# Will this change to a Trainium2 kernel pass its check?

The kernel runs 3 model parts in a row (gemma1b, dsv2, olmo1) on the 8 cores of one Trainium2 chip. It is written with Tile and Bass and kept as a source tree under src/, which a build step joins into one file. The check builds it, runs it in the instruction-level simulator with the race detector on, and compares the outputs with a reference. The source before the change passes.

## The change

~~~diff
--- a/src/common/exchange.py
+++ b/src/common/exchange.py
@@ -10,6 +10,7 @@
         trigger = pool.eng.remote_dma_broadcast_einops(out, in_, remote_sem=arrived, local_sem=read, **word)
         mark = Mark(arrived, trigger.ins.remote_sem_inc())
         mark.read = Mark(read, pool.eng.remote_dma_broadcast_local_sem_inc)
+        mark.ready = after
         self.all_read.append(mark.read)
         return mark
     def gather(self, out, in_, word, after=()):
--- a/src/dsv2/inputs.py
+++ b/src/dsv2/inputs.py
@@ -9,13 +9,13 @@
     k.m["dsv2_small"] = batch.mark()
 def _tiles(k, name):
     return k.ins[f"dsv2_{name}"].rearrange("(k p) c -> p k c", p=128)
-def load_attention(k, after=()):
-    sb, m, load = k.sb, k.m, k.stream.load
-    kv = _tiles(k, "w_kv")
-    m["d_wkv_raw"] = [load(sb["d_wkv_raw"][:, :, 0:128], kv[:, :, bass.ds((k.sp_pid // 2) * 128, 128)], after),
-                      load(sb["d_wkv_raw"][:, :, 128:192], kv[:, :, 512:576])]
-    m["d_wq_raw"] = load(sb["d_wq_raw"][:], _tiles(k, "w_q"))
-    m["d_lift_raw"] = load(sb["d_lift"][:], _tiles(k, "w_lift"))
+def load_kv(k, after=()):
+    kv, raw = _tiles(k, "w_kv"), k.sb["d_wkv_raw"]
+    k.m["d_wkv_raw"] = [k.stream.load(raw[:, :, 0:128], kv[:, :, bass.ds((k.sp_pid // 2) * 128, 128)], after),
+                        k.stream.load(raw[:, :, 128:192], kv[:, :, 512:576])]
+def load_queries(k, after=()):
+    k.m["d_wq_raw"] = k.stream.load(k.sb["d_wq_raw"][:], _tiles(k, "w_q"), after)
+    k.m["d_lift_raw"] = k.stream.load(k.sb["d_lift"][:], _tiles(k, "w_lift"))
 def load_wo(k, after=()):
     k.m["d_wo"] = k.stream.load(k.sb["d_wo"][:], _tiles(k, "w_o"), after)
 def load_up(k, name, part, after):
--- a/src/dsv2/plan.py
+++ b/src/dsv2/plan.py
@@ -10,13 +10,13 @@
         ("qn", [128, 2, 256], BF), ("q_raw", [128, 256], BF), ("q_rot", [128, 256], BF), ("d_t1", [128, 256], F32),
         ("d_t2", [128, 256], F32), ("d_cosT", [128, 256], BF), ("d_sinT", [128, 256], BF), ("d_mix_src", [128, 2, 256], BF),
         ("k_rot", [128, 256], BF), ("kn", [128, 2, 256], BF))
-    at = row("D", 0, ("lat_sq", [128, 4, 256], BF), ("lat_r", [128, 256], F32), ("d_v", [128, 2, 256], BF), ("d_prob", [128, 2, 384], F32),
-             ("d_probn", [128, 2, 384], BF), ("d_probT", [128, 2, 384], BF))
-    at = row("D", at, ("d_mix", [128, 8, 2, 256], BF), ("x2", [128, 2, 256], F32), ("xg_src", [128, 2, 256], BF), ("x2_sq", [128, 2, 256], BF),
-             ("xg", [128, 8, 2, 256], BF), ("r2", [128, 256], F32))
-    assert at <= 32768
-    row("D", 0, ("d_a", [128, 2, 256], F32), ("d_s", [128, 2, 256], BF), ("d_b", [128, 2, 256], BF), ("d_hid", [128, 6, 256], BF))
-    row("D", 10240, ("d_y_src0", [128, 8, 2, 48], BF), ("d_y_src1", [128, 8, 2, 208], BF))
+    row("D", 0, ("lat_sq", [128, 4, 256], BF), ("lat_r", [128, 256], F32), ("d_v", [128, 2, 256], BF), ("d_prob", [128, 2, 384], F32),
+        ("d_probn", [128, 2, 384], BF), ("d_probT", [128, 2, 384], BF), ("x2_sq", [128, 2, 256], BF))
+    row("D", 13312, ("d_mix", [128, 8, 2, 256], BF))
+    row("D", 25600, ("xg_src", [128, 2, 256], BF))
+    row("D", 27136, ("x2", [128, 2, 256], F32))
+    row("D", 0, ("xg", [128, 8, 2, 256], BF), ("r2", [128, 256], F32), ("d_a", [128, 2, 256], F32), ("d_s", [128, 2, 256], BF),
+        ("d_b", [128, 2, 256], BF), ("d_hid", [128, 6, 256], BF), ("d_y_src0", [128, 8, 2, 48], BF), ("d_y_src1", [128, 8, 2, 208], BF))
     row("D", 43712, ("d_y_dst0", [128, 8, 2, 48], BF), ("d_y_dst1", [128, 8, 2, 208], BF), ("y1b", [128, 2, 256], BF),
         ("y1_tok", [128, 2, 256], BF))
 
--- a/src/dsv2/rows.py
+++ b/src/dsv2/rows.py
@@ -7,5 +7,5 @@
     k.dve.wait(t)
     e = k.banks.free[bank] = copy(k.dve, sb["y1_tok"][:, m, :], k.banks.turn(bank, 128, 256))
     src = sb["y1_tok"][:, m, :].rearrange("p (i c) -> p i c", i=2)
-    k.m["y1_rows", m] = k.exchange.gather(k.out_rows[1][:, m, :, :, :], src, "R p i c -> S R p i c", after=[e])
+    k.m["y1_rows", m] = k.exchange.gather(k.out_rows[2][:, m, :, :, :], src, "R p i c -> S R p i c", after=[e])
 
--- a/src/gemma1b/finish.py
+++ b/src/gemma1b/finish.py
@@ -1,6 +1,6 @@
 from src.common.kit import ALU, F32
 from src.common.norms import squares, token_scale
-from src.common.ops import copy, tt, turn
+from src.common.ops import act_copy, tt, turn
 from src.gemma1b.config import GROUPS, KT
 from src.gemma1b.mlp import total
 from src.gemma1b.out import after_norm, own
@@ -9,25 +9,25 @@
     y, ready = total(k, g, bank)
     k.banks.free[bank], a = after_norm(k, g, y, ready, k.g["g_m2"], sum_bank)
     k.dve.wait(a)
-    k.m["y0b", g] = tt(k.dve, sb["y0b"][:, :, t], sb["yg"][:, :, t], sb["x1"][:, :, t], ALU.add)
+    k.m["y0b", g] = tt(k.dve, sb[f"y0b{g}"][:], sb["yg"][:, :, t], sb["x1"][:, :, t], ALU.add)
 def hand_over(k, bank):
     sb = k.sb
-    y, sq = sb["y0b"][:, :, own(0)], sb["nsq"][:, :, own(0)]
+    y, sq = sb["y0b0"][:], sb["nsq"][:, :, own(0)]
     k.m["yT"] = k.exchange.gather(sb["yT"][:], y, "R p k t -> S p R k t", after=[k.m["y0b", 0]])
     a = squares(k, y, k.m["y0b", 0], sq)
     ones = [sb["twos"][:] if kt < 7 else sb["ones"][:] for kt in range(KT)]
     a = token_scale(k, sq, [a, k.m["twos"]], sb.tiny("r_src", [128, 32], F32)[:], 2048, bank, ones)
     k.m["r"] = k.exchange.gather(sb["r"][:], sb["r_src"][:], "R p t -> S p R t", after=[a])
-def rows(k, banks):
-    sb = k.sb
-    k.pe.wait(k.m["y0b", 0], k.m["y0b", 1])
+def rows(k, g, banks):
+    sb, n = k.sb, GROUPS[g][1]
+    k.pe.wait(k.m["y0b", g])
     done = []
     for b, k0, k1 in ((banks[0], 0, 5), (banks[1], 5, 9)):
         k.pe.wait(k.banks.free[b])
         for kt in range(k0, k1):
-            t = turn(k, k.banks.turn(b, 48, 128, 128 * (kt - k0)), sb["y0b"][:, kt, :], k.c["ident"], mark=kt == k1 - 1)
-        k.dve.wait(t)
-        e = k.banks.free[b] = copy(k.dve, sb["y0_tok"][:, 128 * k0 : 128 * k1], k.banks.turn(b, 48, 128 * (k1 - k0)))
+            t = turn(k, k.banks.turn(b, n, 128, 128 * (kt - k0)), sb[f"y0b{g}"][:, kt, :], k.c["ident"], mark=kt == k1 - 1)
+        k.act.wait(t)
+        e = k.banks.free[b] = act_copy(k, sb[f"y0_tok{g}"][:, 128 * k0 : 128 * k1], k.banks.turn(b, n, 128 * (k1 - k0)))
         done.append(e)
-    k.m["y0_rows"] = k.exchange.gather(k.out_rows[0][:, :, :], sb["y0_tok"][:], "R p f -> S R p f", after=done)
+    k.m["y0_rows", g] = k.exchange.gather(k.out_rows[g][:, :, :], sb[f"y0_tok{g}"][:], "R p f -> S R p f", after=done)
 
--- a/src/gemma1b/plan.py
+++ b/src/gemma1b/plan.py
@@ -15,8 +15,9 @@
     assert at <= 32768
     at = row("D", 32768, ("xo", [128, 9, 48], BF), ("nsq", [128, 9, 48], BF), ("yg", [128, 9, 48], F32),
              ("x1", [128, 9, 48], F32), ("x1g", [128, 9, 48], F32), ("h_src0", [128, 9, 32], BF), ("h_src1", [128, 9, 16], BF),
-             ("y0b", [128, 9, 48], BF), ("y0_tok", [48, 1152], BF))
+             ("y0b0", [128, 9, 32], BF), ("y0b1", [128, 9, 16], BF), ("y0_tok0", [32, 1152], BF))
     assert at <= 43712
+    row("D", 29824, ("y0_tok1", [16, 1152], BF))
     at = row("D", 0, ("hT0", [128, 8, 9, 32], BF), ("hT1", [128, 8, 9, 16], BF), ("act1", [128, 2, 256], BF), ("hid", [128, 7, 384], BF))
     at = row("D", at, ("y_src0", [128, 8, 9, 32], BF), ("y_dst0", [128, 8, 9, 32], BF), ("y_src1", [128, 8, 9, 16], BF),
              ("y_dst1", [128, 8, 9, 16], BF))
--- a/src/gemma1b/tables.py
+++ b/src/gemma1b/tables.py
@@ -3,14 +3,16 @@
 def spread_gains(k, bank):
     k.pe.wait(k.m["cos"], k.m["ones"], k.banks.free[bank])
     k.m["head gains"] = mm(k, k.banks.acc(bank, 128, 512), k.sb["ones"][0:1, :], k.sb["head_gains"][0:1, :], True, True, mark=True)
-def build(k, what, bank):
+def build(k, what, bank, part=None):
     sb, dve = k.sb, k.dve
     dve.wait(k.m["head gains"], k.m["cos"] if what == "k" else k.m["own"])
     gains, tail = k.banks.acc(bank, 128, 256, 0 if what == "k" else 256), "" if what == "k" else "_q"
     for rows, tiles in (((slice(0, 128), slice(0, 3)),) if what == "k" else ((slice(0, 128), slice(0, 1)), (slice(0, 64), slice(1, 2)))):
-        for table, src in (("c" + what, "cos" + tail), ("s" + what, "sin" + tail)):
+        for i, (table, src) in enumerate((("c" + what, "cos" + tail), ("s" + what, "sin" + tail))):
             out, x = sb[table][rows, tiles, :], sb[src][rows, tiles, :]
             for half in (0, 1):
+                if part not in (None, 2 * i + half):
+                    continue
                 g = gains[rows, 128 * half : 128 * half + 128].unsqueeze(1).to_broadcast(list(x.shape))
                 k.m["table", what] = tt(dve, out[:, :, 128 * half : 128 * half + 128], x, g, ALU.mult)
     k.banks.free[bank] = k.m["table", what]
--- a/src/main.py
+++ b/src/main.py
@@ -19,11 +19,12 @@
     gemma_plan.place(k)
     dsv2_plan.place(k)
     olmo1_plan.place(k)
-    y0, y1, y2 = k.out_rows = [nc.dram_tensor(f"y{i}_rows", shape, BF) for i, shape in enumerate(([8, 48, 1152], [8, 2, 128, 2, 128], [8, 48, 256]))]
+    shapes = {"y0a": [8, 32, 1152], "y0b": [8, 16, 1152], "y1": [8, 2, 128, 2, 128], "y2": [8, 48, 256]}
+    y0a, y0b, y1, y2 = k.out_rows = [nc.dram_tensor(f"{name}_rows", shape, BF, addr_space="Shared") for name, shape in shapes.items()]
     with tc.tile_critical(name="first"):
         schedule.first(k)
-    nc.sync.dma_start(out=outs[0][0:256, :].rearrange("(r i) d -> r i d", i=32), in_=y0[:, 0:32, :])
-    nc.sync.dma_start(out=outs[0][256:384, :].rearrange("(r i) d -> r i d", i=16), in_=y0[:, 32:48, :])
+    nc.sync.dma_start(out=outs[0][0:256, :].rearrange("(r i) d -> r i d", i=32), in_=y0a[:, :, :])
+    nc.sync.dma_start(out=outs[0][256:384, :].rearrange("(r i) d -> r i d", i=16), in_=y0b[:, :, :])
     done = {}
     k.finished.start()
     with tc.tile_critical(name="second", done=done):
--- a/src/olmo1/out.py
+++ b/src/olmo1/out.py
@@ -16,5 +16,5 @@
         t = turn(k, k.banks.turn(bank, 48, 128, 128 * m), k.sb["y2b"][:, m, :], k.c["ident"], mark=True)
     k.dve.wait(t)
     a = k.banks.free[bank] = copy(k.dve, tok[:], k.banks.turn(bank, 48, 256))
-    k.m["y2_rows"] = k.exchange.gather(k.out_rows[2][:, :, :], tok[:], "R p c -> S R p c", after=[a])
+    k.m["y2_rows"] = k.exchange.gather(k.out_rows[3][:, :, :], tok[:], "R p c -> S R p c", after=[a])
 
--- a/src/olmo1/plan.py
+++ b/src/olmo1/plan.py
@@ -5,7 +5,7 @@
     at = row("C", 0, ("o_v0", [128, 64, 128], BF), ("y1T", [128, 8, 2, 48], BF), ("o_c", [128, 16, 48], BF), ("o_sq", [128, 16, 48], BF),
              ("o_mix", [128, 8, 2, 48], BF))
     assert at <= 22656
-    row("D", 32768, ("o_keys", [128, 2, 16, 128], BF))
+    row("C", 22656, ("o_keys", [128, 2, 16, 128], BF))
     at = row("D", 32768, ("o_v1", [128, 32, 128], BF), ("o_qk", [128, 4, 48], BF), ("o_vT", [128, 96], F32), ("o_q", [128, 96], BF),
              ("o_qxk", [128, 96], F32), ("o_s", [128, 96], F32))
     assert at <= 43712
--- a/src/schedule.py
+++ b/src/schedule.py
@@ -20,27 +20,31 @@
     inputs.load_qkv(k)
     inputs.load_out(k)
     inputs.load_mlp(k, "w_gate")
+    inputs.load_mlp(k, "w_up")
     inputs.pad(k)
     consts.load_second(k)
     d_inputs.load_small(k)
-    warm(k, 8, 7)
+    warm(k, 12, 7)
     consts.turn_gains(k, 0, 7)
+    turn_x.turn_tile(k, 0)
+    turn_x.turn_tile(k, 1)
     tables.spread_gains(k, 7)
-    tables.build(k, "k", 7)
-    turn_x.turn_tile(k, 0)
-    for kt in range(1, 9):
+    for kt in range(2, 9):
         turn_x.turn_tile(k, kt)
-        qkv.keys(k, kt - 1)
+        qkv.keys(k, kt - 2)
+        if kt in (3, 5, 7, 8):
+            tables.build(k, "k", 7, (3, 5, 7, 8).index(kt))
         if kt in (4, 6, 8):
             turn_x.token_squares(k, (4, 6, 8).index(kt))
+    qkv.keys(k, 7)
     qkv.keys(k, 8)
     turn_x.token_scales(k)
-    tables.build(k, "q", 7)
     qkv.project(k, "q", 0)
     qkv.rotate(k, "k", 0, 0)
     qkv.project(k, "q", 1)
     qkv.rotate(k, "k", 1, 1)
     qkv.turn_rotated(k, "k", 0, 0)
+    tables.build(k, "q", 7)
     qkv.project(k, "v", 0)
     qkv.rotate(k, "k", 2, 0)
     qkv.turn_rotated(k, "k", 1, 1)
@@ -60,29 +64,33 @@
     attend.turn_probs(k, 0, 4)
     attend.turn_probs(k, 1, 5)
     attend.mix(k, 7)
-def gemma1b_mlp(k):
+def gemma1b_out(k):
+    inputs.load_mlp(k, "w_down", k.m["mix"].ready)
+    d_inputs.load_kv(k, [k.m["kr", "q", 1], k.m["xo"]])
     consts.turn_gains(k, 1, 6)
+    fold.turn_tables(k, 7)
     out.w_o(k, 0)
-    inputs.load_mlp(k, "w_up", k.m["mix"])
     out.residual(k, 0, 1, 0)
-    act_tables.use(k, "exp")
+    d_inputs.load_queries(k, k.m["hT", 0].ready)
     out.residual(k, 1, 6, 0)
     act_tables.use(k, "gelu")
-    inputs.load_mlp(k, "w_down", k.m["hT", 0])
-    done = [k.m["x1", 1], k.m["hT", 1].read, k.m["y_attn"]]
-    d_inputs.load_attention(k, done)
+def gemma1b_mlp(k):
+    done = [k.m["x1", 1], k.m["y_attn"]]
     d_inputs.load_wo(k)
-    fold.turn_tables(k, 7)
-    d_inputs.load_up(k, "gate", 0, done)
+    for name in ("gate", "up"):
+        for part in (0, 1):
+            d_inputs.load_up(k, name, part, done)
     d_inputs.pad(k, done)
     for j in range(7):
         mlp.up_tile(k, 0, j, ((2, 3)[j % 2], (4, 5)[j % 2]))
-        if j > 1:
-            fold.fold_tile(k, "wkv", j - 2)
+        for i in {1: (0, 1), 2: (2, 3), 3: (4, 5), 4: (6, 7), 5: (8,)}.get(j, ()):
+            fold.fold_tile(k, "wkv", i)
+    fold.fold_tile(k, "wq", 0)
     for m in range(9):
-        mlp.down_tile(k, 0, m, (6, 7, 0)[m % 3], m % 2 == 1)
-        if m < 4:
-            fold.fold_tile(k, "wkv", 5 + m)
+        mlp.down_tile(k, 0, m, (6, 7, 0, 1)[m % 4], m % 2 == 1)
+        if m < 8:
+            fold.fold_tile(k, "wq", m + 1)
+    fold.fold_lift(k)
     for j in range(3):
         mlp.up_tile(k, 1, j, ((2, 3)[j % 2], (4, 5)[j % 2]))
     act_tables.use(k, "exp")
@@ -91,15 +99,17 @@
     act_tables.use(k, "gelu")
     for j in range(3, 7):
         mlp.up_tile(k, 1, j, ((2, 3)[j % 2], (4, 5)[j % 2]))
-        fold.fold_tile(k, "wq", j - 3)
-    act_tables.use(k, "exp")
+    act_tables.use(k, "exp")
+def turn_keys(k, *halves):
+    for n in halves:
+        o_keys.turn_half(k, n // 2, n % 2, (4, 5)[n % 2], n % 2 == 1)
+        if n % 2 and n // 2 < 4:
+            o_inputs.load_keys(k, n // 2 + 2, k.m["keys read", n // 2])
 def dsv2_attention(k):
-    for j in range(4, 9):
-        fold.fold_tile(k, "wq", j)
-    fold.fold_lift(k)
+    k.m["kT free"] = [k.m["hid", 1, 6]]
+    for chunk in (0, 1):
+        o_inputs.load_keys(k, chunk, [k.m["folded"]])
     project.latents(k, 0)
-    for part, name in ((1, "gate"), (0, "up")):
-        d_inputs.load_up(k, name, part, k.m["kvT"])
     for part, bank in ((2, 1), (0, 2), (1, 3)):
         project.query_tile(k, part, bank)
     project.rotate_queries(k, 4)
@@ -116,81 +126,88 @@
     lift.scale_keys(k, 1, 1)
     d_attend.scores(k, 0, 6)
     d_attend.scores(k, 1, 7)
-    finish.finish(k, 1, 2, 3)
+    turn_keys(k, 0, 1)
     for h in (0, 1):
         d_attend.turn_probs(k, h, h)
-        d_attend.mix(k, h, 4 + h)
-    finish.rows(k, (6, 7))
-    d_inputs.load_up(k, "up", 1, k.m["d_mix", 1])
-    k.m["kT free"] = [k.m["hid", 1, 6]]
+        d_attend.mix(k, h, 2 + h)
+    turn_keys(k, 2, 3)
+    finish.finish(k, 1, 0, 1)
+    finish.rows(k, 0, (6, 7))
+    finish.rows(k, 1, (0, 1))
     d_out.w_o(k, (2, 3), 0)
     d_out.w_o(k, (2, 3), 1)
     d_out.residual(k, 0, 2)
     d_out.residual(k, 1, 3)
-    d_out.send_sums(k, 4)
+    d_out.send_sums(k, 6)
+    turn_keys(k, 4, 5, 6, 7)
     o_project.prepare(k)
 def dsv2_mlp_first(k):
-    d_inputs.load_down(k, [k.m["folded"], k.m["xg", 1]])
     d_out.token_scales(k, 5)
     act_tables.use(k, "silu")
     for j in range(6):
         d_mlp.gate(k, 0, j, j % 2)
         d_mlp.up(k, 0, j, 2 + j % 2)
+        if j < 4:
+            turn_keys(k, 8 + j)
+    d_inputs.load_down(k, k.m["keys read", 5])
     for i in (0, 1):
         for s in range(8):
-            d_mlp.down_tile(k, 0, i, s, 4 + s % 3, s % 2 == 1)
-    for i in (0, 1):
-        d_mlp.finish(k, 0, i, 7)
-def dsv2_mlp_rest(k):
-    for j in range(6):
-        d_mlp.gate(k, 1, j, j % 2)
-        d_mlp.up(k, 1, j, 2 + j % 2)
-    for i in (0, 1):
-        for s in range(8):
-            d_mlp.down_tile(k, 1, i, s, 4 + s % 3, s % 2 == 1)
-    for i in (0, 1):
-        d_mlp.finish(k, 1, i, 7)
-        rows.rows(k, i, i)
-def olmo1(k):
-    after = [k.m["hid", 1, 6], k.m["y", 1, 2].read, k.m["y0_rows"].read]
-    for c in (0, 1):
-        o_inputs.load_keys(k, c, after)
-    for c in range(6):
-        for part in (0, 1):
-            o_keys.turn_half(k, c, part, 5 + part, part == 1)
-        if c < 4:
-            o_inputs.load_keys(k, c + 2, k.m["keys read", c])
+            d_mlp.down_tile(k, 0, i, s, 4 + s % 4, s % 2 == 1)
+def dsv2_rest_and_olmo1(k):
+    gate = lambda j: d_mlp.gate(k, 1, j, j % 2)
+    up = lambda j: d_mlp.up(k, 1, j, 2 + j % 2)
+    after = [k.m["y", 1, 2].read, k.m["y0_rows", 1].read]
     for i in range(3):
         o_inputs.load_projection(k, i, after)
-    o_inputs.load_values(k, 0, [k.m["x2", 1], k.m["d_hid", 1, 5]])
+    o_inputs.load_values(k, 0, ())
     o_inputs.load_values(k, 1, ())
-    o_inputs.load_values(k, 2, k.m["keys read", 5])
-    o_inputs.load_wo(k, k.m["y1_rows", 1].read)
+    o_inputs.load_values(k, 2, ())
+    o_inputs.load_wo(k, ())
+    gate(0), up(0)
+    for i in (0, 1):
+        d_mlp.finish(k, 0, i, 7)
+    o_project.send(k)
+    gate(1), up(1)
+    act_tables.use(k, "exp")
+    o_project.center(k, 4)
     for i in range(3):
         o_project.fold(k, i)
-    act_tables.use(k, "exp")
-    o_project.send(k)
-    o_project.center(k, 4)
+    gate(2)
     for i in range(3):
         o_project.project(k, i, 5)
     o_project.token_scales(k, 4)
+    up(2)
     o_project.rotate(k, 6, 5)
-    o_attend.scores(k, 0, 96, 0)
-    o_attend.turn_scores(k, 0, 1, 2)
-    o_attend.softmax(k, 1, 2)
-    o_attend.turn_probs(k, 3, 2)
-    o_attend.mix(k, 0, 96, 0)
-    o_out.w_o(k, 1)
-    o_out.rows(k, 3)
+    gate(3)
+    o_attend.scores(k, 0, 96, 4)
+    up(3)
+    o_attend.turn_scores(k, 4, 5, 6)
+    gate(4)
+    o_attend.softmax(k, 5, 6)
+    up(4)
+    act_tables.use(k, "silu")
+    o_attend.turn_probs(k, 7, 6)
+    o_attend.mix(k, 0, 96, 4)
+    gate(5), up(5)
+    act_tables.use(k, "exp")
+    o_out.w_o(k, 4)
+    o_out.rows(k, 5)
+    for i in (0, 1):
+        for s in range(8):
+            d_mlp.down_tile(k, 1, i, s, (0, 1, 2, 3, 6)[s % 5], s % 2 == 1)
+    for i in (0, 1):
+        d_mlp.finish(k, 1, i, 7)
+        rows.rows(k, i, i)
 def first(k):
     gemma1b_attention(k)
+    gemma1b_out(k)
     gemma1b_mlp(k)
     dsv2_attention(k)
-    k.pool.wait(k.m["y0_rows"], k.exchange.all_read)
+    k.pool.wait(k.m["y0_rows", 0], k.m["y0_rows", 1])
 def second(k):
+    k.pool.wait(k.exchange.all_read)
     dsv2_mlp_first(k)
-    dsv2_mlp_rest(k)
-    olmo1(k)
+    dsv2_rest_and_olmo1(k)
     k.pool.wait(k.m["y1_rows", 0], k.m["y1_rows", 1], k.m["y2_rows"], k.exchange.all_read)
     k.finished.mark_all()
 
~~~

## Review

No result has been printed yet; the change moves several tiles in rows C and D, reorders src/schedule.py and gives marks a ready field. This first call asks how the schedule before the change orders all phases, since loads and overwrites moved there.

~~~text
$ cat -n src/schedule.py | sed -n '1,80p'
1	from src.common import act_tables, consts
2	from src.common.warm import warm
3	from src.dsv2 import attend as d_attend
4	from src.dsv2 import fold, lift, project, rows
5	from src.dsv2 import inputs as d_inputs
6	from src.dsv2 import mlp as d_mlp
7	from src.dsv2 import out as d_out
8	from src.gemma1b import attend, finish, inputs, mlp, out, qkv, tables, turn_x
9	from src.olmo1 import attend as o_attend
10	from src.olmo1 import inputs as o_inputs
11	from src.olmo1 import keys as o_keys
12	from src.olmo1 import out as o_out
13	from src.olmo1 import project as o_project
14	def gemma1b_attention(k):
15	    k.read_core_index()
16	    consts.load_first(k)
17	    inputs.load_x(k)
18	    inputs.load_small(k)
19	    act_tables.use(k, "exp")
20	    inputs.load_qkv(k)
21	    inputs.load_out(k)
22	    inputs.load_mlp(k, "w_gate")
23	    inputs.pad(k)
24	    consts.load_second(k)
25	    d_inputs.load_small(k)
26	    warm(k, 8, 7)
27	    consts.turn_gains(k, 0, 7)
28	    tables.spread_gains(k, 7)
29	    tables.build(k, "k", 7)
30	    turn_x.turn_tile(k, 0)
31	    for kt in range(1, 9):
32	        turn_x.turn_tile(k, kt)
33	        qkv.keys(k, kt - 1)
34	        if kt in (4, 6, 8):
35	            turn_x.token_squares(k, (4, 6, 8).index(kt))
36	    qkv.keys(k, 8)
37	    turn_x.token_scales(k)
38	    tables.build(k, "q", 7)
39	    qkv.project(k, "q", 0)
40	    qkv.rotate(k, "k", 0, 0)
41	    qkv.project(k, "q", 1)
42	    qkv.rotate(k, "k", 1, 1)
43	    qkv.turn_rotated(k, "k", 0, 0)
44	    qkv.project(k, "v", 0)
45	    qkv.rotate(k, "k", 2, 0)
46	    qkv.turn_rotated(k, "k", 1, 1)
47	    qkv.rotate(k, "q", 0, 1)
48	    qkv.values(k, 0)
49	    qkv.project(k, "v", 1)
50	    qkv.turn_rotated(k, "k", 2, 0)
51	    qkv.rotate(k, "q", 1, 0)
52	    qkv.turn_rotated(k, "q", 0, 1)
53	    attend.scores(k, 0, 2)
54	    qkv.values(k, 1)
55	    qkv.project(k, "v", 2)
56	    qkv.turn_rotated(k, "q", 1, 0)
57	    attend.scores(k, 1, 3)
58	    qkv.values(k, 2)
59	    turn_x.own_x(k, 6)
60	    attend.turn_probs(k, 0, 4)
61	    attend.turn_probs(k, 1, 5)
62	    attend.mix(k, 7)
63	def gemma1b_mlp(k):
64	    consts.turn_gains(k, 1, 6)
65	    out.w_o(k, 0)
66	    inputs.load_mlp(k, "w_up", k.m["mix"])
67	    out.residual(k, 0, 1, 0)
68	    act_tables.use(k, "exp")
69	    out.residual(k, 1, 6, 0)
70	    act_tables.use(k, "gelu")
71	    inputs.load_mlp(k, "w_down", k.m["hT", 0])
72	    done = [k.m["x1", 1], k.m["hT", 1].read, k.m["y_attn"]]
73	    d_inputs.load_attention(k, done)
74	    d_inputs.load_wo(k)
75	    fold.turn_tables(k, 7)
76	    d_inputs.load_up(k, "gate", 0, done)
77	    d_inputs.pad(k, done)
78	    for j in range(7):
79	        mlp.up_tile(k, 0, j, ((2, 3)[j % 2], (4, 5)[j % 2]))
80	        if j > 1:
~~~

Lines 14 to 80 of src/schedule.py show part of the order before the change, with w_up loaded after the mark mix. Next question: which tiles does src/gemma1b/plan.py place in each row, and at which offsets, so that moved tiles can be compared with their neighbours?

~~~text
$ cat -n src/gemma1b/plan.py | sed -n '1,60p'
1	from src.common.kit import BF, F32
2	from src.gemma1b.config import FF, KT, PAD
3	def place(k):
4	    row = k.sb.row
5	    row("A", 0, ("x_tok", [128, 3, 1152], BF), ("xT", [128, 9, 384], BF), ("w_qkv", [128, 9, 768], BF), ("w_o", [128, 8, 1152], BF))
6	    row("B", 0, ("w_gate", [128, KT * FF + PAD], BF), ("w_up", [128, KT * FF + PAD], BF), ("w_down", [128, 7, 1152], BF))
7	    row("C", 22656, ("junk", [128, 3, 1152], BF), ("x48", [48, 1152], BF))
8	    at = row("D", 0, ("mask", [128, 2, 384], BF), ("cos", [128, 3, 128], BF), ("sin", [128, 3, 128], BF),
9	             ("head_gains", [1, 512], BF), ("ck", [128, 3, 256], F32), ("sk", [128, 3, 256], F32),
10	             ("cq", [128, 2, 256], F32), ("sq", [128, 2, 256], F32), ("kT", [128, 2, 384], BF), ("qT", [128, 2, 192], BF),
11	             ("v", [128, 3, 256], BF), ("t1", [128, 2, 256], F32), ("t2", [128, 2, 256], F32), ("kr", [128, 2, 256], BF),
12	             ("prob", [128, 2, 384], F32), ("probn", [128, 2, 384], BF), ("probT", [128, 3, 192], BF))
13	    at = row("D", at, ("mix_src", [128, 8, 2, 24], BF), ("mix", [128, 8, 2, 24], BF), ("cos_q", [128, 2, 128], BF),
14	             ("sin_q", [128, 2, 128], BF))
15	    assert at <= 32768
16	    at = row("D", 32768, ("xo", [128, 9, 48], BF), ("nsq", [128, 9, 48], BF), ("yg", [128, 9, 48], F32),
17	             ("x1", [128, 9, 48], F32), ("x1g", [128, 9, 48], F32), ("h_src0", [128, 9, 32], BF), ("h_src1", [128, 9, 16], BF),
18	             ("y0b", [128, 9, 48], BF), ("y0_tok", [48, 1152], BF))
19	    assert at <= 43712
20	    at = row("D", 0, ("hT0", [128, 8, 9, 32], BF), ("hT1", [128, 8, 9, 16], BF), ("act1", [128, 2, 256], BF), ("hid", [128, 7, 384], BF))
21	    at = row("D", at, ("y_src0", [128, 8, 9, 32], BF), ("y_dst0", [128, 8, 9, 32], BF), ("y_src1", [128, 8, 9, 16], BF),
22	             ("y_dst1", [128, 8, 9, 16], BF))
23	    assert at <= 29824
~~~

Part of the order before the change is known from src/schedule.py lines 14 to 80. Next question: which tiles does src/dsv2/plan.py place in each row, and at which offsets?

~~~text
$ cat -n src/dsv2/plan.py | sed -n '1,50p'
1	from src.common.kit import BF, F32
2	from src.dsv2.config import FF, PAD
3	def place(k):
4	    row = k.sb.row
5	    row("C", 0, ("d_wq", [128, 9, 384], BF), ("d_wkv", [128, 9, 192], BF), ("d_lift", [128, 4, 512], BF), ("d_wo", [128, 16, 256], BF),
6	        ("d_down", [128, 6, 2048], BF))
7	    row("C", 27264, ("d_wq_raw", [128, 16, 384], BF), ("d_wkv_raw", [128, 16, 192], BF))
8	    row("A", 0, ("d_gate", [128, 16 * FF + PAD], BF), ("d_up", [128, 16 * FF + PAD], BF))
9	    row("D", 43712, ("yT", [128, 8, 9, 32], BF), ("r", [128, 8, 32], F32), ("kvT", [128, 8, 2, 128], BF), ("kv_src", [128, 2, 128], BF),
10	        ("qn", [128, 2, 256], BF), ("q_raw", [128, 256], BF), ("q_rot", [128, 256], BF), ("d_t1", [128, 256], F32),
11	        ("d_t2", [128, 256], F32), ("d_cosT", [128, 256], BF), ("d_sinT", [128, 256], BF), ("d_mix_src", [128, 2, 256], BF),
12	        ("k_rot", [128, 256], BF), ("kn", [128, 2, 256], BF))
13	    at = row("D", 0, ("lat_sq", [128, 4, 256], BF), ("lat_r", [128, 256], F32), ("d_v", [128, 2, 256], BF), ("d_prob", [128, 2, 384], F32),
14	             ("d_probn", [128, 2, 384], BF), ("d_probT", [128, 2, 384], BF))
15	    at = row("D", at, ("d_mix", [128, 8, 2, 256], BF), ("x2", [128, 2, 256], F32), ("xg_src", [128, 2, 256], BF), ("x2_sq", [128, 2, 256], BF),
16	             ("xg", [128, 8, 2, 256], BF), ("r2", [128, 256], F32))
17	    assert at <= 32768
18	    row("D", 0, ("d_a", [128, 2, 256], F32), ("d_s", [128, 2, 256], BF), ("d_b", [128, 2, 256], BF), ("d_hid", [128, 6, 256], BF))
19	    row("D", 10240, ("d_y_src0", [128, 8, 2, 48], BF), ("d_y_src1", [128, 8, 2, 208], BF))
20	    row("D", 43712, ("d_y_dst0", [128, 8, 2, 48], BF), ("d_y_dst1", [128, 8, 2, 208], BF), ("y1b", [128, 2, 256], BF),
21	        ("y1_tok", [128, 2, 256], BF))
~~~

Part of the order before the change is known from src/schedule.py lines 14 to 80. Next question: which tiles does src/olmo1/plan.py place in rows C and D, and where does o_keys land after the change?

~~~text
$ cat -n src/olmo1/plan.py | sed -n '1,50p'
1	from src.common.kit import BF, F32
2	def place(k):
3	    row = k.sb.row
4	    row("B", 0, ("o_kT", [128, 96, 128], BF), ("o_w", [128, 16, 768], BF))
5	    at = row("C", 0, ("o_v0", [128, 64, 128], BF), ("y1T", [128, 8, 2, 48], BF), ("o_c", [128, 16, 48], BF), ("o_sq", [128, 16, 48], BF),
6	             ("o_mix", [128, 8, 2, 48], BF))
7	    assert at <= 22656
8	    row("D", 32768, ("o_keys", [128, 2, 16, 128], BF))
9	    at = row("D", 32768, ("o_v1", [128, 32, 128], BF), ("o_qk", [128, 4, 48], BF), ("o_vT", [128, 96], F32), ("o_q", [128, 96], BF),
10	             ("o_qxk", [128, 96], F32), ("o_s", [128, 96], F32))
11	    assert at <= 43712
12	    row("D", 62176 - 8192, ("o_wo", [128, 16, 256], BF))
13	    row("D", 31744, ("o_e", [96, 128], F32), ("o_p", [96, 128], BF), ("o_pT", [128, 96], BF))
~~~

The three plans gave the rows. o_keys at C 22656 spans 8192 bytes, to 30848, so it crosses d_down and d_wq_raw from 27264. d_mix at D 13312 crosses y_src0 and y_dst0, and xg at 0 crosses d_v and d_prob. Next question: in what order does the rest of src/schedule.py before the change run?

~~~text
$ cat -n src/schedule.py | sed -n '80,159p'
80	        if j > 1:
81	            fold.fold_tile(k, "wkv", j - 2)
82	    for m in range(9):
83	        mlp.down_tile(k, 0, m, (6, 7, 0)[m % 3], m % 2 == 1)
84	        if m < 4:
85	            fold.fold_tile(k, "wkv", 5 + m)
86	    for j in range(3):
87	        mlp.up_tile(k, 1, j, ((2, 3)[j % 2], (4, 5)[j % 2]))
88	    act_tables.use(k, "exp")
89	    finish.finish(k, 0, 1, 6)
90	    finish.hand_over(k, 7)
91	    act_tables.use(k, "gelu")
92	    for j in range(3, 7):
93	        mlp.up_tile(k, 1, j, ((2, 3)[j % 2], (4, 5)[j % 2]))
94	        fold.fold_tile(k, "wq", j - 3)
95	    act_tables.use(k, "exp")
96	def dsv2_attention(k):
97	    for j in range(4, 9):
98	        fold.fold_tile(k, "wq", j)
99	    fold.fold_lift(k)
100	    project.latents(k, 0)
101	    for part, name in ((1, "gate"), (0, "up")):
102	        d_inputs.load_up(k, name, part, k.m["kvT"])
103	    for part, bank in ((2, 1), (0, 2), (1, 3)):
104	        project.query_tile(k, part, bank)
105	    project.rotate_queries(k, 4)
106	    for m in range(9):
107	        mlp.down_tile(k, 1, m, (5, 6, 7)[m % 3], m % 2 == 1)
108	    lift.latent_squares(k)
109	    lift.keys(k, 0, 0)
110	    lift.keys(k, 1, 1)
111	    lift.latent_scales(k, 2)
112	    project.rotate_keys(k, 4)
113	    lift.values(k, 0, 3)
114	    lift.values(k, 1, 5)
115	    lift.scale_keys(k, 0, 0)
116	    lift.scale_keys(k, 1, 1)
117	    d_attend.scores(k, 0, 6)
118	    d_attend.scores(k, 1, 7)
119	    finish.finish(k, 1, 2, 3)
120	    for h in (0, 1):
121	        d_attend.turn_probs(k, h, h)
122	        d_attend.mix(k, h, 4 + h)
123	    finish.rows(k, (6, 7))
124	    d_inputs.load_up(k, "up", 1, k.m["d_mix", 1])
125	    k.m["kT free"] = [k.m["hid", 1, 6]]
126	    d_out.w_o(k, (2, 3), 0)
127	    d_out.w_o(k, (2, 3), 1)
128	    d_out.residual(k, 0, 2)
129	    d_out.residual(k, 1, 3)
130	    d_out.send_sums(k, 4)
131	    o_project.prepare(k)
132	def dsv2_mlp_first(k):
133	    d_inputs.load_down(k, [k.m["folded"], k.m["xg", 1]])
134	    d_out.token_scales(k, 5)
135	    act_tables.use(k, "silu")
136	    for j in range(6):
137	        d_mlp.gate(k, 0, j, j % 2)
138	        d_mlp.up(k, 0, j, 2 + j % 2)
139	    for i in (0, 1):
140	        for s in range(8):
141	            d_mlp.down_tile(k, 0, i, s, 4 + s % 3, s % 2 == 1)
142	    for i in (0, 1):
143	        d_mlp.finish(k, 0, i, 7)
144	def dsv2_mlp_rest(k):
145	    for j in range(6):
146	        d_mlp.gate(k, 1, j, j % 2)
147	        d_mlp.up(k, 1, j, 2 + j % 2)
148	    for i in (0, 1):
149	        for s in range(8):
150	            d_mlp.down_tile(k, 1, i, s, 4 + s % 3, s % 2 == 1)
151	    for i in (0, 1):
152	        d_mlp.finish(k, 1, i, 7)
153	        rows.rows(k, i, i)
154	def olmo1(k):
155	    after = [k.m["hid", 1, 6], k.m["y", 1, 2].read, k.m["y0_rows"].read]
156	    for c in (0, 1):
157	        o_inputs.load_keys(k, c, after)
158	    for c in range(6):
159	        for part in (0, 1):
~~~

The rows are known from the three plans, with o_keys crossing d_down and d_wq_raw. Next question: how does src/common/exchange.py wait, trigger and count for a gather or a send, and what can the new field ready hold?

~~~text
$ cat -n src/common/exchange.py | sed -n '1,60p'
1	from src.common.lanes import Mark
2	class Exchange:
3	    def __init__(self, k):
4	        self.k, self.all_read = k, []
5	    def _send(self, after, out, in_, **word):
6	        pool = self.k.pool
7	        pool.wait(after)
8	        n = len(self.all_read)
9	        arrived, read = self.k.tc.alloc_semaphore(f"arrived{n}"), self.k.tc.alloc_semaphore(f"read{n}")
10	        trigger = pool.eng.remote_dma_broadcast_einops(out, in_, remote_sem=arrived, local_sem=read, **word)
11	        mark = Mark(arrived, trigger.ins.remote_sem_inc())
12	        mark.read = Mark(read, pool.eng.remote_dma_broadcast_local_sem_inc)
13	        self.all_read.append(mark.read)
14	        return mark
15	    def gather(self, out, in_, word, after=()):
16	        return self._send(after, out, in_, repeat=word)
17	    def scatter(self, out, in_, word, after=()):
18	        return self._send(after, out, in_, rearrange=word)
~~~

src/common/exchange.py lines 5 to 14 let the Pool engine wait for after, give each exchange two semaphores of its own, and read marks sit apart. Question: what do all lines of src/dsv2/out.py that wait, write or send say, and which marks guard d_mix, xg and x2?

~~~text
$ grep -rnE 'wait\(|gather\(|scatter\(|sb\[|k\.m\[|^def |free\[|banks\.|load\(' src/dsv2/out.py
6:def w_o(k, banks, h):
8:    k.pe.wait(k.m["d_mix", h], k.m["d_wo"])
10:        k.pe.wait(k.banks.free[banks[m]] if h == 0 else None)
12:            k.m["d_out", m] = mm(k, k.banks.acc(banks[m], 128, 256), sb["d_wo"][:, 2 * r + h, 128 * m : 128 * m + 128], sb["d_mix"][:, r, h, :],
14:def residual(k, m, bank):
17:    dve.wait(k.m["d_out", m])
18:    x = sb["yT"][:, :, bass.ds((k.dve_pid * 2 + m) % YT, 1), :]
19:    a = k.banks.free[bank] = k.m["x2", m] = tt(dve, shape(sb["x2"][:, m, :]), shape(k.banks.acc(bank, 128, 256)), x, ALU.add)
20:    dve.wait(a)
21:    g = ts(dve, sb["xg_src"][:, m, :], sb["x2"][:, m, :], k.g["d_m"][:, m : m + 1], ALU.mult)
22:    k.m["xg", m] = k.exchange.gather(sb["xg"][:, :, m, :], sb["xg_src"][:, m, :], "R p t -> S p R t", after=[g])
23:    k.m["x2_sq", m] = squares(k, sb["x2"][:, m, :], a, sb["x2_sq"][:, m, :])
24:def send_sums(k, bank):
28:    k.pe.wait(k.m["x2_sq", 0], k.m["x2_sq", 1], k.m["ones"], k.banks.free[bank])
31:            t = mm(k, k.banks.acc(bank, 128, 1, i), sb["x2_sq"][:, m, 128 * i : 128 * i + 128], sb["ones"][:, 0:1], m == 0, m == 1, mark=m == 1)
32:    k.dve.wait(t)
33:    a = k.banks.free[bank] = copy(k.dve, src[:], k.banks.acc(bank, 128, 2))
34:    k.m["part"] = k.exchange.gather(sb["part"][:], src[:], "R p c -> S p R c", after=[a])
35:def token_scales(k, bank):
38:    k.dve.wait(k.m["part"])
39:    a = k.dve.done(k.nc.vector.tensor_reduce(out=total[:], in_=sb["part"][:].rearrange("p r c -> p c r"), axis=X, op=ALU.add))
40:    k.act.wait(a, k.m["eps"])
41:    a = rsqrt(k, scale[:], scale[:], total[:], 1.0 / 2048, sb["eps"][:])
42:    k.pe.wait(a, k.m["ident_f"], k.banks.free[bank])
44:        t = mm(k, k.banks.acc(bank, 128, 128, 128 * i), scale[:, i : i + 1].to_broadcast([128, 128]), sb["ident_f"][:], True, True, mark=True)
45:    k.dve.wait(t)
46:    k.m["r2"] = k.banks.free[bank] = copy(k.dve, sb["r2"][:], k.banks.acc(bank, 128, 256))
~~~

src/common/exchange.py gives each exchange its own semaphores. Question: what does src/dsv2/fold.py read and write, on which engines and banks, and where does the mark folded get its value?

~~~text
$ cat -n src/dsv2/fold.py | sed -n '1,60p'
1	from src.common.kit import ALU, BF, F32
2	from src.common.ops import copy, stt, ts, turn
3	LAST = 62176
4	def _pairs(out, src, temp):
5	    if out.shape[1] == 192:
6	        return [(out, src, temp)]
7	    by_head = lambda a: a.rearrange("p (h c) -> p h c", h=2)
8	    return [(by_head(out[:, 0:256]), by_head(src)[:, :, 0:128], by_head(temp)[:, :, 0:128]),
9	            (by_head(out[:, 256:384]), by_head(src)[:, :, 128:192], by_head(temp)[:, :, 128:192])]
10	def fold_tile(k, what, j):
11	    sb, dve, g = k.sb, k.dve, k.g["d_a"]
12	    if "fold" not in sb.tensors:
13	        sb.put("fold", [128, 384], F32, "D", LAST - 1536)
14	    dest, raw, n = sb[f"d_{what}"], sb[f"d_{what}_raw"], {"wkv": 192, "wq": 384}[what]
15	    temp = sb["fold"][:, 0:n]
16	    dve.wait(k.m[f"d_{what}_raw"], k.m["gains1"], k.m.get("folded"))
17	    if j < 7:
18	        a = ts(dve, temp, raw[:, j + 9, :], g[:, j + 9 : j + 10], ALU.mult)
19	        dve.wait(a)
20	    for out, src, t in _pairs(dest[:, j, :], raw[:, j, :], temp):
21	        if j < 7:
22	            a = stt(dve, out, src, g[:, j : j + 1], t, ALU.mult, ALU.add)
23	        else:
24	            a = ts(dve, out, src, g[:, j : j + 1], ALU.mult)
25	    k.m["folded"] = k.m[f"d_{what}"] = a
26	def fold_lift(k):
27	    k.dve.wait(k.m["d_lift_raw"], k.m["gains1"])
28	    for j in range(4):
29	        k.m["d_lift"] = ts(k.dve, k.sb["d_lift"][:, j, :], k.sb["d_lift"][:, j, :], k.g["d_c"][:, j : j + 1], ALU.mult)
30	def turn_tables(k, bank):
31	    wide = k.sb.put("d_wide", [128, 2, 2, 4, 32], BF, "D", LAST - 1024)
32	    k.pool.wait(k.m["dsv2_small"])
33	    for at, name in enumerate(("cos", "sin")):
34	        for i in (0, 1):
35	            a = copy(k.pool, wide[:, at, i], k.sb[f"d_{name}"][:, i, :].unsqueeze(1).to_broadcast([128, 4, 32]))
36	    k.pe.wait(a, k.banks.free[bank])
37	    for at in (0, 1):
38	        for i in (0, 1):
39	            src = wide[:, at, i].rearrange("p a b -> p (a b)")
40	            t = turn(k, k.banks.turn(bank, 128, 128, 256 * at + 128 * i), src, k.c["ident"], mark=i == 1)
41	    k.act.wait(t)
42	    from_psum = lambda name, at: k.act.done(k.nc.scalar.copy(k.sb[name][:], k.banks.turn(bank, 128, 256, at)))
43	    from_psum("d_cosT", 0)
44	    k.m["d_tables"] = k.banks.free[bank] = from_psum("d_sinT", 256)
~~~

Sizes of gemma1b/plan.py lines 8 to 13 put mix_src at D 29056 to 29824, and new x2 runs to 29184. Question: how does src/gemma1b/attend.py build the mark mix and its after list, which ready would hold for the w_down load?

~~~text
$ cat -n src/gemma1b/attend.py | sed -n '1,80p'
1	from src.common.ops import act_copy, copy, mm, turn
2	from src.common.softmax import row_softmax
3	from src.gemma1b.config import SCALE
4	ROWS = (128, 64)
5	def scores(k, a, bank):
6	    sb, n = k.sb, ROWS[a]
7	    k.pe.wait(k.m["kT"], k.m["qT"][a], k.m["own"], k.banks.free[bank])
8	    s = k.banks.acc(bank, n, 384)
9	    mm(k, s, k.c["ident"][0:n, 0:n], sb["mask"][0:n, a, :], True, False)
10	    for half in (0, 1):
11	        t = mm(k, s, sb["qT"][:, half, 128 * a : 128 * a + n], sb["kT"][:, half, :], False, half == 1, mark=half == 1)
12	    k.m["prob", a], k.banks.free[bank] = row_softmax(k, f"g{a}", [(s, sb["prob"][0:n, a, :], sb["probn"][0:n, a, :])], t, SCALE)
13	def turn_probs(k, a, bank):
14	    sb, n = k.sb, ROWS[a]
15	    k.pe.wait(k.m["prob", a], k.banks.free[bank])
16	    for i in range(3):
17	        t = turn(k, k.banks.turn(bank, 128, n, n * i), sb["probn"][0:n, a, 128 * i : 128 * i + 128], k.c["ident"][0:n, 0:n], mark=i == 2)
18	    out, src = sb["probT"][:, :, 128 * a : 128 * a + n], k.banks.turn(bank, 128, 3 * n).rearrange("p (i t) -> p i t", i=3)
19	    lane = (k.dve, k.act)[a]
20	    lane.wait(t)
21	    k.m["probT", a] = k.banks.free[bank] = copy(lane, out, src) if a == 0 else act_copy(k, out, src)
22	def mix(k, bank):
23	    sb = k.sb
24	    k.pe.wait(k.m["probT", 0], k.m["probT", 1], k.m["v"], k.banks.free[bank])
25	    for half in (0, 1):
26	        for i in range(3):
27	            t = mm(k, k.banks.acc(bank, 128, 192, 192 * half), sb["v"][:, i, 128 * half : 128 * half + 128], sb["probT"][:, i, :],
28	                   i == 0, i == 2, mark=i == 2)
29	    src, out = k.banks.acc(bank, 128, 384).rearrange("p (h t) -> p h t", h=2), sb["mix_src"][:].rearrange("p s h t -> p h s t")
30	    k.dve.wait(t)
31	    copy(k.dve, out[:, :, :, 0:16], src[:, :, 0:128].rearrange("p h (s t) -> p h s t", s=8))
32	    e = copy(k.dve, out[:, :, :, 16:24], src[:, :, 128:192].rearrange("p h (s t) -> p h s t", s=8))
33	    k.banks.free[bank] = e
34	    k.m["mix"] = k.exchange.scatter(sb["mix"][:].rearrange("p r h t -> p r (h t)"), sb["mix_src"][:].rearrange("p s h t -> p s (h t)"),
35	                                    "R p S f -> S p R f", after=[e])
~~~

attend.py makes mix.ready a DVE mark. Question: which banks and waits does src/gemma1b/mlp.py use in up_tile, down_tile and total, now that down_tile takes bank 1?

~~~text
$ cat -n src/gemma1b/mlp.py | sed -n '1,80p'
1	from src.common.kit import ACT, ALU
2	from src.common.ops import act_copy, activate, copy, mm, tt
3	from src.gemma1b.config import FF, GROUPS, HIDDEN, KT
4	def up_tile(k, g, j, banks):
5	    sb, pe = k.sb, k.pe
6	    first, n = GROUPS[g]
7	    (h0, size), cols, c0, slot = HIDDEN[j], 8 * n, 8 * first, j % 2
8	    for w, bank in zip(("w_gate", "w_up"), banks):
9	        pe.wait(k.m["hT", g], k.m[w], k.m["pad"], k.banks.free[bank])
10	        for kt in range(KT):
11	            t = mm(k, k.banks.acc(bank, 128, cols), sb[w][:, FF * kt + h0 : FF * kt + h0 + 128], sb[f"hT{g}"][:, :, kt, :],
12	                   kt == 0, kt == KT - 1, mark=kt == KT - 1)
13	        if w == "w_gate":
14	            k.act.wait(t, k.m.get(("act1 free", slot)))
15	            a = k.banks.free[bank] = activate(k, sb["act1"][0:size, slot, 0:cols], k.banks.acc(bank, size, cols), ACT.Gelu_apprx_tanh)
16	    k.dve.wait(a, t)
17	    e = tt(k.dve, sb["hid"][0:size, j, c0 : c0 + cols], sb["act1"][0:size, slot, 0:cols], k.banks.acc(banks[1], size, cols), ALU.mult)
18	    k.banks.free[banks[1]] = k.m["act1 free", slot] = k.m["hid", g, j] = e
19	def down_tile(k, g, m, bank, on_act):
20	    sb, pe = k.sb, k.pe
21	    first, n = GROUPS[g]
22	    cols, c0 = 8 * n, 8 * first
23	    src, dst = sb[f"y_src{g}"], sb[f"y_dst{g}"]
24	    pe.wait(k.m["w_down"], k.banks.free[bank])
25	    for j, (_, size) in enumerate(HIDDEN):
26	        pe.wait(k.m["hid", g, j])
27	        t = mm(k, k.banks.acc(bank, 128, cols), sb["w_down"][0:size, j, 128 * m : 128 * m + 128], sb["hid"][0:size, j, c0 : c0 + cols],
28	               j == 0, j == 6, mark=j == 6)
29	    out, y = src[:, :, m, :], k.banks.acc(bank, 128, cols).rearrange("p (s t) -> p s t", s=8)
30	    lane = k.act if on_act else k.dve
31	    lane.wait(t)
32	    e = k.banks.free[bank] = act_copy(k, out, y) if on_act else copy(k.dve, out, y)
33	    k.m.setdefault(("y parts", g), []).append(e)
34	    if m % 3 == 2:
35	        part = slice(m - 2, m + 1)
36	        k.m["y", g, m // 3] = k.exchange.scatter(dst[:, :, part, :], src[:, :, part, :], "R p S k t -> S p R k t", after=k.m["y parts", g])
37	def total(k, g, bank, chunks=(0, 1, 2)):
38	    n = GROUPS[g][1]
39	    y = k.banks.acc(bank, 128, 9 * n).rearrange("p (k t) -> p k t", k=KT)
40	    for c in chunks:
41	        k.pe.wait(k.m["y", g, c], k.banks.free[bank])
42	        for r in range(8):
43	            t = mm(k, y[:, 3 * c : 3 * c + 3, :], k.c["ident"], k.sb[f"y_dst{g}"][:, r, 3 * c : 3 * c + 3, :], r == 0, r == 7, mark=r == 7)
44	    return y, t
~~~

The banks of gemma1b/mlp.py are waited by free, and fold_tile in fold.py ends by setting the mark folded. Question: in src/olmo1/keys.py, which engine reads o_keys, what does the mark keys read hold, and where is kT free waited?

~~~text
$ grep -rnE . src/olmo1/keys.py
1:from src.common.ops import act_copy, copy, turn
2:from src.olmo1.config import CHUNK
3:def turn_half(k, chunk, part, bank, on_act):
4:    sb = k.sb
5:    k.pe.wait(k.m["keys", chunk], k.banks.free[bank])
6:    for i in range(8):
7:        t = turn(k, k.banks.turn(bank, 128, 128, 128 * i), sb["o_keys"][:, chunk % 2, 8 * part + i, :], k.c["ident"], mark=i == 7)
8:    k.m["keys read", chunk] = t
9:    pair = CHUNK * chunk + 8 * part
10:    out, src = sb["o_kT"][:, pair : pair + 8, :].rearrange("p a s -> p (a s)"), k.banks.turn(bank, 128, 1024)
11:    lane = k.act if on_act else k.dve
12:    lane.wait(t, k.m["kT free"])
13:    e = k.banks.free[bank] = act_copy(k, out, src) if on_act else copy(k.dve, out, src)
14:    k.m.setdefault("o_kT", []).append(e)
~~~

The head gains must stay in bank 7 until tables.build for q, which now comes after project q 0 and q 1. Question: which bank numbers does BANK hold in src/gemma1b/qkv.py?

~~~text
$ cat -n src/gemma1b/qkv.py | sed -n '1,48p'
1	import concourse.bass as bass
2	from src.common.kit import ACT, ALU, F32
3	from src.common.ops import activate, copy, mm, rsqrt, stt, tt, turn
4	from src.gemma1b.config import KT
5	COLS = {"k": slice(0, 256), "v": slice(256, 512), "q": slice(512, 768)}
6	BANK = {("k", 0): 2, ("k", 1): 3, ("k", 2): 4, ("q", 0): 5, ("q", 1): 6, ("v", 0): 7, ("v", 1): 0, ("v", 2): 1}
7	def _mm(k, what, i, kt):
8	    w, n = k.sb["w_qkv"][:, kt, COLS[what]], _rows(what, i)
9	    if what == "q":
10	        x = k.sb["xT"][:, kt, bass.ds(k.pe_parity + 256 * i, n, step=2)]
11	    else:
12	        x = k.sb["xT"][:, kt, 128 * i : 128 * i + 128]
13	    return mm(k, k.banks.acc(BANK[what, i], n, 256), x, w, kt == 0, kt == KT - 1, mark=kt == KT - 1)
14	def keys(k, kt):
15	    k.pe.wait(k.m["xT"][kt], k.m["w_k"], [k.banks.free[BANK["k", i]] for i in range(3)])
16	    for i in range(3):
17	        k.m["proj", "k", i] = _mm(k, "k", i, kt)
18	def project(k, what, i):
19	    k.pe.wait(k.m["xT"], k.m[f"w_{what}"], k.banks.free[BANK[what, i]])
20	    for kt in range(KT):
21	        k.m["proj", what, i] = _mm(k, what, i, kt)
22	def values(k, i):
23	    bank = BANK["v", i]
24	    k.act.wait(k.m["proj", "v", i], k.m["r"])
25	    e = activate(k, k.sb["v"][:, i, :], k.banks.acc(bank, 128, 256), ACT.Copy, scale=k.sb["x_r"][:, i : i + 1])
26	    k.banks.free[bank] = e
27	    k.m.setdefault("v", []).append(e)
28	def _rows(what, i):
29	    return 64 if (what, i) == ("q", 1) else 128
30	def rotate(k, what, i, slot):
31	    sb, dve, pool, n = k.sb, k.dve, k.pool, _rows(what, i)
32	    if "h_ssq" not in sb.tensors:
33	        sb.tiny("h_ssq", [128, 5], F32), sb.tiny("h_rr", [128, 5], F32)
34	    src, at = k.banks.acc(BANK[what, i], n, 256), i + 3 * (what == "q")
35	    ssq, rr = sb["h_ssq"][0:n, at : at + 1], sb["h_rr"][0:n, at : at + 1]
36	    k.act.wait(k.m["proj", what, i], k.m.get("junk"))
37	    a = k.m["junk"] = activate(k, sb["junk"][0:n, 0, 0:256], src, ACT.Square, accum=ssq)
38	    k.act.wait(a, k.m["ew"])
39	    a = rsqrt(k, rr, rr, ssq, 1.0 / 256, sb["x_ew"][0:n, i : i + 1])
40	    dve.wait(a, k.m["table", what], k.m.get(("t free", slot)))
41	    c, s = "c" + what, "s" + what
42	    t1, t2, kr = sb["t1"][0:n, slot, :], sb["t2"][0:n, slot, :], sb["kr"][0:n, slot, :]
43	    stt(dve, t1, src, rr, sb[c][0:n, i, :], ALU.mult, ALU.mult)
44	    a = stt(dve, t2, src, rr, sb[s][0:n, i, :], ALU.mult, ALU.mult)
45	    k.banks.free[BANK[what, i]] = a
46	    pool.wait(a, k.m.get(("kr free", slot)))
47	    tt(pool, kr[:, 0:128], t1[:, 0:128], t2[:, 128:256], ALU.subtract)
48	    k.m["t free", slot] = k.m["kr", what, i] = tt(pool, kr[:, 128:256], t1[:, 128:256], t2[:, 0:128], ALU.add)
~~~

The last lines showed BANK without bank 7 for q or k, so the head gains survive until project v 0. The question is what the check says with addr_space Shared and the unread files open.

## Verdict

1. The change moves loads earlier, moves tiles, interleaves olmo1 with the second MLP group and moves the wait for all_read at the end of first to the start of second; the one at the end of second stays.
2. Gains: q tables are built after project q, but BANK gives q banks 5 and 6; v 0 waits for bank 7.
3. o_keys at C 22656 to 30848 crosses d_wq_raw from 27264; its first two loads, chunks 0 and 1, wait for folded. d_down waits for keys read 5, a PE mark set after both halves.
4. o_kT crosses w_gate and w_up; turn_half waits for kT free, which is hid 1 6.
5. xg at D 0 to 8192 crosses d_v and d_prob. A peer sends xg after w_o, which waits for both d_mix gathers.
6. d_mix at D 13312 crosses y_src0 and y_dst0, xg_src crosses y_dst1, finished by finish 1.
7. Weightiest risk: x2 ends at 29184 over mix_src from 29056, and o_v1 crosses h_src and y0b0 without a read wait. Arrivals at peers and their later replies likely order these. The old xg, a remote write, crossed mix_src likewise.
8. Open: the detector's rule for step 7, addr_space Shared, and the unread attend.py and lift.py of dsv2.

Forecast: passes.

## The check

~~~text
tile_stack_gemma1b_dsv2_olmo1.py: 42 modules, 1442 lines
Relative error of output 0 in the simulator: 4.914e-03
Relative error of output 1 in the simulator: 6.593e-03
Relative error of output 2 in the simulator: 7.527e-03
1 passed
~~~

## What the pass rests on

The run passed with relative errors of 4.914e-03, 6.593e-03 and 7.527e-03, so none of the steps left open in the trace fired; why not is not shown. The wait weighed now is folded ahead of the first two o_keys loads, since the change alone put o_keys over d_wq_raw. Does the check fail once this wait is gone?

In dsv2_attention the loads of o_keys chunks 0 and 1 wait for the mark folded, the last DVE write of the wq fold. Chunk 1 fills C 26752 to 30848, and d_wq_raw starts at C 27264, so the wait keeps the load off raw weights that fold_tile still reads. The load_up calls just ahead of it on the SP queue name x1 1 and y_attn as their waits. Without it the DMA write of chunk 1 has no order with the DVE reads of d_wq_raw, nor with the load that fills it, and a data race should be reported.

~~~diff
--- a/src/schedule.py
+++ b/src/schedule.py
@@ -108,7 +108,7 @@
 def dsv2_attention(k):
     k.m["kT free"] = [k.m["hid", 1, 6]]
     for chunk in (0, 1):
-        o_inputs.load_keys(k, chunk, [k.m["folded"]])
+        o_inputs.load_keys(k, chunk, ())
     project.latents(k, 0)
     for part, bank in ((2, 1), (0, 2), (1, 3)):
         project.query_tile(k, part, bank)
~~~

Data race: likely a RaceCondition between the DMA write of o_keys and an access to d_wq_raw, either the DVE read in src/dsv2/fold.py or the load that fills it.

~~~text
tile_stack_gemma1b_dsv2_olmo1.py: 42 modules, 1442 lines
E   concourse.bass_interp.WorkerRaceCondition: Worker process crashed during simulation: 1 (exit code 1), 2 (exit code 1), 3 (exit code 1), 4 (exit code 1), 5 (exit code 1), 6 (exit code 1), 7 (exit code 1), 8 (exit code 1)
E   Worker 1 raised bass_rust.RaceCondition: Single-core race (core 0)
E   WRITE(timed_kernel/o_keys_195) without proper synchronization with prior op WRITE(timed_kernel/d_wq_raw_148) that updates stream15 to 16, but this WRITE only waited on stream15 >= 0. Both are SDMA packets (numbered per (queue, engine) ring, over the whole run, in the order their producers registered them): prior is packets on HWDGE queue of SP (qSPDynamicHW) engines 0,1,2,3,4,5,6,7,8,9,10,11,12,13,14,15 (#15 on engine 0); current is packets on HWDGE queue of SP (qSPDynamicHW) engines 0,1,2,3,4,5,6,7,8,9,10,11,12,13,14,15 (#23 on engine 0): same ring (engine 0), but no packet from #15 up to (not including) #23 carries DMB or WB, and a bit on the later packet itself orders nothing before it. Remedy: DMB or WB on the earlier packet (or one between them) if the producer can set it, else wait the earlier DMA's semaphore before issuing the later one.
E   Prior Instruction I-790 :  SP DMACopy wait:S[lane_dve]>=56 out=[dt.bfloat16@timed_kernel/d_wq_raw_148_set:[[6144, 128], [384, 16], [1, 384]]] in=[dt.bfloat16@dsv2_w_q_set:[[384, 128], [49152, 16], [1, 384]]] queue=qSPDynamicHW mode=Copy oob_is_err=True cce_op=AluOpType.bypass single_packet=False ant_dge_precooked=True  update:S[stream15]+=16 layer=timed_kernel
E   Current Instruction I-1465 :  SP DMACopy wait:S[stream7]>=16 out=[dt.bfloat16@timed_kernel/o_keys_195_set+2048:[[4096, 128], [128, 16], [1, 128]]] in=[dt.bfloat16@olmo1_k_past_set+524288:[[128, 128], [32768, 16], [1, 128]]] queue=qSPDynamicHW mode=Copy oob_is_err=True cce_op=AluOpType.bypass single_packet=False ant_dge_precooked=True  update:S[stream7]+=16 layer=timed_kernel
E   Prior WRITE AP: PhysicalAccessPattern(ap=[[6144, 128], [384, 16], [1, 384]], offset=0, dtype=dt.bfloat16, dynamic_ap_info=None, memref='timed_kernel/d_wq_raw_148', memsetref='timed_kernel/d_wq_raw_148_set', shape_register=None, bass_ap=None)
E   Current WRITE AP: PhysicalAccessPattern(ap=[[4096, 128], [128, 16], [1, 128]], offset=2048, dtype=dt.bfloat16, dynamic_ap_info=None, memref='timed_kernel/o_keys_195', memsetref='timed_kernel/o_keys_195_set', shape_register=None, bass_ap=None)
E   Shadow view of prior WRITE:546
E   Shadow view of current WRITE:554
E   Prior Instruction Traceback:
E     File "test_sim_stack_gemma1b_dsv2_olmo1.py", line 1161, in test_tile_stack_gemma1b_dsv2_olmo1
E       _rtest()
E     File "test_sim_stack_gemma1b_dsv2_olmo1.py", line 867, in test_tile_stack_gemma1b_dsv2_olmo1
E       _ret = tile_stack_gemma1b_dsv2_olmo1_kernel(tc, ins, outs)
E     File "src/main.py:25, in tile_stack_gemma1b_dsv2_olmo1_kernel
E       schedule__first(k)
E     File "src/schedule.py:203, in schedule__first
E       schedule__gemma1b_out(k)
E     File "src/schedule.py:74, in schedule__gemma1b_out
E       dsv2_inputs__load_queries(k, k.m["hT", 0].ready)
E     File "src/dsv2/inputs.py:17, in dsv2_inputs__load_queries
E       k.m["d_wq_raw"] = k.stream.load(k.sb["d_wq_raw"][:], dsv2_inputs___tiles(k, "w_q"), after)
E     File "src/common/stream.py:13, in load
E       sp.eng.dma_start(out=out, in_=in_).then_inc(self.ring[slot], 16)
E   Current Instruction Traceback:
E     File "test_sim_stack_gemma1b_dsv2_olmo1.py", line 1161, in test_tile_stack_gemma1b_dsv2_olmo1
E       _rtest()
E     File "test_sim_stack_gemma1b_dsv2_olmo1.py", line 867, in test_tile_stack_gemma1b_dsv2_olmo1
E       _ret = tile_stack_gemma1b_dsv2_olmo1_kernel(tc, ins, outs)
E     File "src/main.py:25, in tile_stack_gemma1b_dsv2_olmo1_kernel
E       schedule__first(k)
E     File "src/schedule.py:205, in schedule__first
E       schedule__dsv2_attention(k)
E     File "src/schedule.py:111, in schedule__dsv2_attention
E       olmo1_inputs__load_keys(k, chunk, ())
E     File "src/olmo1/inputs.py:4, in olmo1_inputs__load_keys
E       k.m["keys", chunk] = k.stream.load(k.sb["o_keys"][:, chunk % 2], k.ins["olmo1_k_past"][b : b + olmo1_config__CHUNK, h, :, :].rearrange("b s e -> s b e"), after)
E     File "src/common/stream.py:13, in load
E       sp.eng.dma_start(out=out, in_=in_).then_inc(self.ring[slot], 16)
E   caused by RuntimeError: in instruction I-1465: OpDebugInfo(OpDebugInfoData { op_name: None, tensorizer_id: None, filename: Some("tile_stack_gemma1b_dsv2_olmo1.py"), lineno: Some(125), bass_funcname: Some("common_stream__Stream.load"), kernel_name: Some("test_tile_stack_gemma1b_dsv2_olmo1:timed_kernel"), 
E   (The other workers' errors are in this exception's `raised`, and on stderr.)
1 failed
~~~

## Why

In src/olmo1/plan.py the changed kernel places o_keys at C 22656 to 30848, across d_wq_raw, which starts at C 27264. In src/schedule.py the loads of chunks 0 and 1 wait for folded, the last DVE write of the wq fold; the DVE had waited for the d_wq_raw load before that fold. With this wait taken away, the check reported a RaceCondition: the write of o_keys, on the same SP queue, had no wait on stream15 for the write of d_wq_raw. The report names these two writes, not the DVE reads, and the runs do not show what orders x2 over mix_src or o_v1 over h_src and y0b0. In these runs, a load over d_wq_raw held with folded waited for ahead of it, as before the change, and failed without that wait, though later on the same SP queue.

Read before the verdict: src/schedule.py:1-80, src/gemma1b/plan.py:1-60, src/dsv2/plan.py:1-50, src/olmo1/plan.py:1-50, src/schedule.py:80-159, src/common/exchange.py:1-60, src/dsv2/fold.py:1-60, src/gemma1b/attend.py:1-80, src/gemma1b/mlp.py:1-80, src/gemma1b/qkv.py:1-48.
